# Will this change to a Trainium2 kernel pass its check?

The kernel runs 3 model parts in a row (amd135, samvit, qwen05) on the 8 cores of one Trainium2 chip. It is written with Tile and Bass and kept as a source tree under src/, which a build step joins into one file. The check builds it, runs it in the instruction-level simulator with the race detector on, and compares the outputs with a reference. The source before the change passes.

## The change

~~~diff
--- a/src/amd135/attend.py
+++ b/src/amd135/attend.py
@@ -5,7 +5,7 @@
 def unit(k, r, i):
     kind, j = ORDER[i]
     if kind == "E" and j % 2 == 0:
-        k.pe.wait_ge(k.s.ka[r][j // 2], 16)
+        k.pe.wait_ge(k.s.kf, 48 * r + 8 * j + 16)
     {"E": scores.early, "L": scores.late, "T": scores.flip}[kind](k, r, j)
 def emit(k, r):
     s = k.s
--- a/src/amd135/columns.py
+++ b/src/amd135/columns.py
@@ -33,7 +33,7 @@
     pe.wait_ge(s.ex, m + 1)
     if w == 0:
         pe.wait_ge(s.va, r + 1)
-        pe.wait_ge((s.vr0, s.vr1)[r], 16)
+        pe.wait_ge(s.vf, 16 * r + 16)
         if 3 * r + g:
             pe.wait_ge(s.mi, 3 * r + g)
     for hd in range(2):
--- a/src/amd135/finish.py
+++ b/src/amd135/finish.py
@@ -1,9 +1,8 @@
-from src.amd135.config import LAYERS
 from src.common import exchange, sends
 def hand_over(k, value):
     t, s = k.t, k.s
     k.pool.wait_ge(s.x, value)
-    exchange.wait_credits(k, s.crd, LAYERS)
+    exchange.wait_credits(k, s.crd, 1)
     exchange.scatter_rows(k, t.xs[:], t.xb[:], s.xa, s.lxa)
     sends.to_rank0(k, lambda r: k.y0_all[:, r], t.xb[:], s.y0a, s.ly0)
 
--- a/src/amd135/gather.py
+++ b/src/amd135/gather.py
@@ -1,27 +1,40 @@
-from src.amd135.config import PAIRS
+from src.amd135.config import LAYERS, PAIRS
 from src.amd135.qkv import PIECES
 from src.common import exchange
+from src.common.kinds import BF, P
+def buffers(k):
+    shared = lambda name, shape: k.nc.dram_tensor(name, shape, BF, addr_space="Shared")
+    k.keys_all = [[shared(f"keys{r}{g}", [P, 8, 256]) for g in range(PIECES)] for r in range(LAYERS)]
+    k.values_all = [shared(f"values{r}", [P, 8, 780]) for r in range(LAYERS)]
 def keys_and_values(k, r):
     t, s = k.t, k.s
-    if r:
-        exchange.wait_credits(k, s.crd, r)
     for g in range(PIECES):
         k.pool.wait_ge(s.kt, 3 * r + g + 1)
         piece = t.kT[:, 2 * g : 2 * g + 2].rearrange("p c n -> p (c n)")
-        exchange.gather(k, t.kg[:, :, 256 * g : 256 * g + 256], piece, s.ka[r][g], s.lk)
+        exchange.gather(k, k.keys_all[r][g][:, :, :], piece, s.ka[r][g], s.lk)
     k.pool.wait_ge(s.va, r + 1)
-    exchange.gather_rows(k, t.vg, t.vA[:].rearrange("p h e -> p (h e)"), (s.vr0, s.vr1)[r], s.lv)
+    exchange.gather_rows(k, k.values_all[r][:, :, :], t.vA[:].rearrange("p h e -> p (h e)"), (s.vr0, s.vr1)[r], s.lv)
     in_order(k, r)
+def fetch(k, r):
+    t, s, sp = k.t, k.s, k.sp
+    if r:
+        sp.wait_ge(s.pvd, 12 * r)
+        sp.wait_ge(s.kl, 6 * r)
+    for g in range(PIECES):
+        sp.wait_ge(s.ka[r][g], exchange.SHARED)
+        sp.dma_start(t.kg[:, :, 256 * g : 256 * g + 256], k.keys_all[r][g][:, :, :]).then_inc(s.kf, 16)
+    sp.wait_ge((s.vr0, s.vr1)[r], exchange.SHARED)
+    sp.dma_start(t.vg[:], k.values_all[r][:, :, :]).then_inc(s.vf, 16)
 def in_order(k, r):
     t, s = k.t, k.s
     src = t.kg[:].rearrange("p r (h b i) -> p h b r i", h=PAIRS, b=8)
     for hp in range(PAIRS):
         if hp % 2 == 0:
-            k.pool.wait_ge(s.ka[r][hp // 2], exchange.ARRIVED)
+            k.pool.wait_ge(s.kf, 48 * r + 8 * hp + 16)
         out = t.kt[:, hp].rearrange("p (b r i) -> p b r i", b=8, r=8)
         k.pool.tensor_copy(out, src[:, hp]).then_inc(s.kl, 1)
-def release(k, r):
+def release(k):
     s = k.s
-    k.pool.wait_ge(s.pvd, 12 * r + 12)
+    k.pool.wait_ge(s.pvd, 12 * LAYERS)
     exchange.give_credits(k, s.crd, s.crl)
 
--- a/src/common/exchange.py
+++ b/src/common/exchange.py
@@ -1,9 +1,10 @@
 from src.common.kinds import CORES
 ARRIVED = 16
+SHARED = 32
 def gather(k, dst, src, arrived, left):
     k.pool.remote_dma_broadcast_einops(dst, src, remote_sem=arrived, local_sem=left, repeat="R p f -> S p R f")
 def gather_rows(k, dst, src, arrived, left):
-    k.pool.remote_dma_broadcast_einops(dst[:], src, remote_sem=arrived, local_sem=left, repeat="R (b i) f -> S (R i) b f", sizes={"i": 16})
+    k.pool.remote_dma_broadcast_einops(dst, src, remote_sem=arrived, local_sem=left, repeat="R (b i) f -> S (R i) b f", sizes={"i": 16})
 def scatter_rows(k, dst, src, arrived, left):
     k.pool.remote_dma_broadcast_einops(dst, src, remote_sem=arrived, local_sem=left, rearrange="R (S i) f -> S (R i) f", sizes={"i": 16})
 def give_credits(k, credit, left):
--- a/src/common/signals.py
+++ b/src/common/signals.py
@@ -1,7 +1,7 @@
 NAMES = """
 x xb ss ht tp rs cs st3 rv
 qkv rp kr va tk kt qt
-lk lv vr0 vr1 kl crd crl
+lk lv vr0 vr1 kf vf kl crd crl
 mx mxf st ex pvd mi tm mt o
 gu sg hid th hT2 dn
 hx rx lhx px lpx po xr
--- a/src/schedule.py
+++ b/src/schedule.py
@@ -40,14 +40,13 @@
     consts.load_turns(k)
     stream.fill_all(k, 1, first[1:3], used[1:])
     consts.load_masks(k)
-    k.sp.wait_ge(s.lk, 48)
+    gather.fetch(k, 0)
     stream.fill_all(k, 3, first[3:], used[3:])
-    k.sp.wait_ge(s.lv, 16)
     stream.fill_all(k, LOADS, second[0:3], used[LOADS:])
     k.sp.wait_ge(s.px, 16)
     stream.fill_all(k, LOADS + 3, second[3:], used[LOADS + 3 :])
     consts.load_later(k)
-    k.sp.wait_ge(s.lv, 32)
+    gather.fetch(k, 1)
     consts.load_bias(k)
     n, loads = sam_config.FIRST_LOAD, list(sam_plan.loads(k))
     stream.fill_all(k, n, loads[0:3], used[n:])
@@ -62,7 +61,8 @@
     stream.fill_all(k, q_config.FIRST_LOAD, q_plan.loads(k), used[3:])
 def amd135(k):
     s = k.s
-    tensors = k.used(AMD135) + [k.y0_all[:, :, :]]
+    shared = [d[:, :, :] for d in (*k.keys_all[0], *k.keys_all[1], *k.values_all)]
+    tensors = k.used(AMD135) + [k.y0_all[:, :, :]] + shared
     with k.tc.tile_critical(done=k.ended(tensors, (s.ep, s.ea, s.ev, s.eg, s.es))):
         feed(k)
         for r in range(LAYERS):
@@ -86,7 +86,8 @@
             out.turned(k, r, 1)
             out.product(k, r, 1, weight)
             out.residual(k, r)
-            gather.release(k, r)
+            if r == 1:
+                gather.release(k)
             norm.rms(k, 2 * r + 1, 2 * r + 1, consts.gain(k, 12 + 6 * r), EPS)
             halves.swap_rows(k, r, True)
             if r == 1:
@@ -95,8 +96,8 @@
             halves.send_part(k, r)
             halves.residual(k, r, k.t.xb[:] if r == LAYERS - 1 else k.t.x[:])
         finish.hand_over(k, 2 * LAYERS)
-        for sem, n in ((s.lk, 48), (s.lv, 16), (s.crl, 16)):
-            k.pool.wait_ge(sem, n * LAYERS)
+        for sem, n in ((s.lk, 48 * LAYERS), (s.lv, 16 * LAYERS), (s.crl, 16)):
+            k.pool.wait_ge(sem, n)
         k.pool.wait_ge(s.lxa, 16)
         k.pool.wait_ge(s.ly0, 4)
         k.close((s.dn, 4), (s.po, 2), (s.x, 4))
@@ -159,6 +160,7 @@
     nc = k.nc
     k.y1_all = nc.dram_tensor("y1_all", [P, CORES, 768], BF)
     k.y0_all = nc.dram_tensor("y0_all", [P, CORES, 768], BF)
+    gather.buffers(k)
     first_meeting(k)
     consts.load(k)
     consts.build(k)
~~~

## Review

The change moves the gathered keys and values into Shared DRAM and fetches them from the SP queue. Which order of calls and waits does src/schedule.py lay down in feed and at the start of amd135?

~~~text
$ cat -n src/schedule.py | sed -n '1,80p'
1	from concourse import mybir
2	from src.amd135 import attend, finish, gather, mlp, plan, qkv
3	from src.amd135.config import EPS, LAYERS, LOADS
4	from src.common import consts, halves, norm, out, pe, stream
5	from src.common.arena import RING
6	from src.common.kinds import BF, CORES, P
7	from src.qwen05 import begin, cache
8	from src.qwen05 import config as q_config
9	from src.qwen05 import finish as q_finish
10	from src.qwen05 import mix as q_mix
11	from src.qwen05 import mlp as q_mlp
12	from src.qwen05 import norm as q_norm
13	from src.qwen05 import out as q_out
14	from src.qwen05 import plan as q_plan
15	from src.qwen05 import qkv as q_qkv
16	from src.qwen05 import scores as q_scores
17	from src.samvit import attend as sam_attend
18	from src.samvit import config as sam_config
19	from src.samvit import finish as sam_finish
20	from src.samvit import mlp as sam_mlp
21	from src.samvit import plan as sam_plan
22	from src.samvit import qkv as sam_qkv
23	from src.samvit import swap
24	AMD135 = """ring kg vg kt eye mask maskw vecs cs csr x xb hT ra rb kr qr kT vA qT mE mL mT pT rs4 mix mixT sg hid hidT stat
25	xs brow hank turn mnew tabT vrow gains hank32 cs2 tq tabB kn hB rB pr po"""
26	SAMVIT = "ring eye vecs brow hank x xb hT kT vA qT mE mT pT rs4 mix mixT hid hidT stat lnst xs kp vp kn kpos xq hB pr po"
27	QWEN05 = """ring eye vecs turn ones ones32 mnew stat kpos xq pgh pgx yq qx qa qs qm qh qk qc qg qn vt ma mb mc nm d28 qw qwn rq qo
28	ph px sq hq yp ys yb yo"""
29	def first_meeting(k):
30	    t, nc = k.t, k.nc
31	    nc.gpsimd.memset(t.knock[:], 0.0)
32	    with k.tc.collective(replica_groups=[list(range(CORES))], shared_outs=[t.knocks[:]], sems=1) as cc:
33	        inc = cc.remote_dma_broadcast_einops(t.knocks[:], t.knock[:], remote_sem=cc.sems[0], repeat="R p f -> S p R f")
34	        cc.wait_inc(cc.sems[0], inc, acquire=[t.knocks[:]], block_collective=True)
35	def feed(k):
36	    s = k.s
37	    used = [None] * RING + plan.used(s, 0) + plan.used(s, 1)
38	    first, second = (list(plan.loads(k, r)) for r in range(LAYERS))
39	    stream.fill_all(k, 0, first[0:1], used)
40	    consts.load_turns(k)
41	    stream.fill_all(k, 1, first[1:3], used[1:])
42	    consts.load_masks(k)
43	    k.sp.wait_ge(s.lk, 48)
44	    stream.fill_all(k, 3, first[3:], used[3:])
45	    k.sp.wait_ge(s.lv, 16)
46	    stream.fill_all(k, LOADS, second[0:3], used[LOADS:])
47	    k.sp.wait_ge(s.px, 16)
48	    stream.fill_all(k, LOADS + 3, second[3:], used[LOADS + 3 :])
49	    consts.load_later(k)
50	    k.sp.wait_ge(s.lv, 32)
51	    consts.load_bias(k)
52	    n, loads = sam_config.FIRST_LOAD, list(sam_plan.loads(k))
53	    stream.fill_all(k, n, loads[0:3], used[n:])
54	    k.sp.wait_ge(s.pvd, 24)
55	    cache.load(k)
56	def feed_more(k):
57	    s = k.s
58	    used, n, loads = plan.used(s, 0)[5:] + plan.used(s, 1) + sam_plan.used(s), sam_config.FIRST_LOAD, list(sam_plan.loads(k))
59	    k.sp.wait_ge(s.xa, 16)
60	    stream.fill_all(k, n + 3, loads[3:], used)
61	    k.sp.wait_ge(s.lpv, 16)
62	    stream.fill_all(k, q_config.FIRST_LOAD, q_plan.loads(k), used[3:])
63	def amd135(k):
64	    s = k.s
65	    tensors = k.used(AMD135) + [k.y0_all[:, :, :]]
66	    with k.tc.tile_critical(done=k.ended(tensors, (s.ep, s.ea, s.ev, s.eg, s.es))):
67	        feed(k)
68	        for r in range(LAYERS):
69	            norm.rms(k, 2 * r, 2 * r, consts.gain(k, 6 * r), EPS)
70	            if r == 0:
71	                consts.build_turns(k)
72	                k.pe.wait_ge(s.ht, 2)
73	                pe.warm(k, 5, 8)
74	            qkv.products(k, r)
75	            qkv.turns(k, r)
76	            qkv.leave(k, r)
77	            if r == 0:
78	                consts.build_masks(k)
79	            gather.keys_and_values(k, r)
80	            if r == 1:
~~~

The lines of src/schedule.py from 81 on hold the rest of the loop over rounds and the start of run, where the change adds gather.buffers. Which waits and which order stand in those lines?

~~~text
$ cat -n src/schedule.py | sed -n '81,160p'
81	                consts.spread_bias(k)
82	            attend.emit(k, r)
83	            weight = lambda c, r=r: stream.row(k, *plan.narrow(r, plan.WO + c), 768)
84	            out.product(k, r, 0, weight)
85	            out.turn(k, r, 1)
86	            out.turned(k, r, 1)
87	            out.product(k, r, 1, weight)
88	            out.residual(k, r)
89	            gather.release(k, r)
90	            norm.rms(k, 2 * r + 1, 2 * r + 1, consts.gain(k, 12 + 6 * r), EPS)
91	            halves.swap_rows(k, r, True)
92	            if r == 1:
93	                consts.build_later(k)
94	            mlp.emit(k, r)
95	            halves.send_part(k, r)
96	            halves.residual(k, r, k.t.xb[:] if r == LAYERS - 1 else k.t.x[:])
97	        finish.hand_over(k, 2 * LAYERS)
98	        for sem, n in ((s.lk, 48), (s.lv, 16), (s.crl, 16)):
99	            k.pool.wait_ge(sem, n * LAYERS)
100	        k.pool.wait_ge(s.lxa, 16)
101	        k.pool.wait_ge(s.ly0, 4)
102	        k.close((s.dn, 4), (s.po, 2), (s.x, 4))
103	def samvit(k):
104	    s = k.s
105	    tensors = k.used(SAMVIT) + [k.y1_all[:, :, :]]
106	    with k.tc.tile_critical(done=k.ended(tensors, (s.ep, s.ea, s.ev, s.eg, s.es))):
107	        feed_more(k)
108	        sam_finish.begin(k)
109	        norm.layer(k, sam_config.NORM, 0, sam_config.X0, sam_config.G_A, sam_config.B_A, sam_config.EPS)
110	        sam_qkv.products(k)
111	        sam_qkv.leave(k)
112	        swap.keys_and_values(k)
113	        cache.turn(k)
114	        sam_attend.emit(k)
115	        weight = lambda i: stream.row(k, *sam_plan.narrow(sam_plan.WO + i), 768)
116	        out.product(k, sam_config.ROUND, 0, weight, (sam_qkv.bias(k, sam_config.B_O), k.t.brow))
117	        out.turn(k, sam_config.ROUND, 1)
118	        out.turned(k, sam_config.ROUND, 1)
119	        out.product(k, sam_config.ROUND, 1, weight)
120	        out.residual(k, sam_config.ROUND)
121	        norm.layer(k, sam_config.NORM + 1, 1, sam_config.X0 + 1, sam_config.G_M, sam_config.B_M, sam_config.EPS)
122	        halves.swap_rows(k, sam_config.ROUND, False)
123	        sam_mlp.emit(k)
124	        halves.send_part(k, sam_config.ROUND)
125	        halves.residual(k, sam_config.ROUND, k.t.xb[:])
126	        sam_finish.hand_over(k)
127	        k.sp.wait_ge(s.y0a, 32)
128	        for sem, n in ((s.lpk, 16), (s.lpv, 16), (s.ly1, 4), (s.lhx, 26), (s.lpx, 48)):
129	            k.pool.wait_ge(sem, n)
130	        k.close((s.dn, 6), (s.po, 3), (s.x, 7))
131	def qwen05(k):
132	    t, s = k.t, k.s
133	    tensors = k.used(QWEN05)
134	    with k.tc.tile_critical(done=k.ended(tensors, (s.ep, s.ea, s.ev, s.eg, s.es))):
135	        begin.emit(k)
136	        q_norm.emit(k, t.qx[:], q_config.G_A, t.qh[:], 1, 1, 0)
137	        q_finish.clear(k)
138	        q_qkv.products(k)
139	        q_qkv.turns(k)
140	        q_scores.products(k)
141	        q_scores.maxima(k)
142	        q_scores.weights(k)
143	        q_mix.products(k)
144	        q_mix.leave(k)
145	        q_out.product(k)
146	        q_norm.emit(k, t.px[:], q_config.G_M, t.ph[:], 9, 19, 3)
147	        q_out.gather(k)
148	        q_mlp.products(k)
149	        q_mlp.gates(k)
150	        q_mlp.down(k)
151	        q_finish.emit(k)
152	        for sem, n in ((s.lpg, 32), (s.ly2, 4)):
153	            k.pool.wait_ge(sem, n)
154	        for arm in k.pool.switch_core_id(n=128):
155	            if arm.logical % 8 == 0:
156	                k.pool.wait_ge(s.lhq, 16)
157	        k.close((s.qp, 13), (s.qa, 3), (s.qd, 28))
158	def run(k):
159	    nc = k.nc
160	    k.y1_all = nc.dram_tensor("y1_all", [P, CORES, 768], BF)
~~~

The order of SP in feed is known from lines 35 to 55. Where in src/ are the semaphores kl, pvd, crd, lk, lv, ka, vr0, vr1, va and kt incremented or awaited, and where are kg and vg touched?

~~~text
$ grep -rnE 's\.(kl|pvd|crd|crl|lk|lv|ka|vr0|vr1|va|kt|px)\b|t\.(kg|vg)\b|"crd"' src
src/samvit/swap.py:5:    k.pool.wait_ge(s.kt, 3 * ROUND + 1)
src/samvit/swap.py:7:    k.pool.wait_ge(s.va, ROUND + 1)
src/samvit/attend.py:55:        pe.wait_ge(s.va, ROUND + 1)
src/samvit/attend.py:65:    last.then_inc(s.pvd, 1)
src/samvit/attend.py:69:    k.pe.wait_ge(s.va, ROUND + 1)
src/samvit/qkv.py:38:    k.dve.tensor_tensor(t.kT[:], rows(0), over(B_K), ALU.add).then_inc(s.kt, 1)
src/samvit/qkv.py:40:    k.act.copy(t.vA[:, :, 0:64], t.pair(1)[:, 0:768].rearrange("p (h e) -> p h e", e=64)).then_inc(s.va, 1)
src/schedule.py:43:    k.sp.wait_ge(s.lk, 48)
src/schedule.py:45:    k.sp.wait_ge(s.lv, 16)
src/schedule.py:47:    k.sp.wait_ge(s.px, 16)
src/schedule.py:50:    k.sp.wait_ge(s.lv, 32)
src/schedule.py:54:    k.sp.wait_ge(s.pvd, 24)
src/schedule.py:98:        for sem, n in ((s.lk, 48), (s.lv, 16), (s.crl, 16)):
src/common/halves.py:17:    sends.to_neighbour(k, [(t.pr[:], t.po[:], s.px, 16)], s.lpx)
src/common/halves.py:23:    v.wait_ge(s.px, 16 * i + 16)
src/common/consts.py:99:    k.pool.wait_ge(s.kl, 12)
src/common/softmax.py:31:        k.act.wait_ge(s.pvd, m - KEPT + 1)
src/common/softmax.py:41:    k.dve.wait_ge(s.pvd, done)
src/amd135/columns.py:10:        pe.wait_ge(s.kl, 6 * r + 2 * g + 2)
src/amd135/columns.py:35:        pe.wait_ge(s.va, r + 1)
src/amd135/columns.py:36:        pe.wait_ge((s.vr0, s.vr1)[r], 16)
src/amd135/columns.py:47:                last = add(pe, out, t.pT[:, m % 4, a, at : at + n], t.vg[:, 2 * w + u, v0 : v0 + 65], start=first, stop=end)
src/amd135/columns.py:48:    last.then_inc(s.pvd, 1)
src/amd135/finish.py:6:    exchange.wait_credits(k, s.crd, LAYERS)
src/amd135/scores.py:10:    keys = t.kg[:].rearrange("p r (h i) -> p h r i", h=6)[:, hp, :, 0:64]
src/amd135/scores.py:19:    keys = t.kg[:].rearrange("p r (h i) -> p h r i", h=6)[:, hp, :, 64:128]
src/amd135/attend.py:8:        k.pe.wait_ge(k.s.ka[r][j // 2], 16)
src/amd135/attend.py:13:    k.pe.wait_ge(s.va, r + 1)
src/amd135/qkv.py:29:        k.pe.wait_ge(s.kt, 3 * r + 1)
src/amd135/qkv.py:34:    k.pe.wait_ge(s.kt, 3 * r + 2)
src/amd135/qkv.py:65:        a.wait_ge(s.lk, 48 * r)
src/amd135/qkv.py:66:        a.wait_ge(s.lv, 16 * r)
src/amd135/qkv.py:70:        a.copy(dst, t.bank16(6 + g % 2)[:, 0:256]).then_inc(s.kt, 1)
src/amd135/qkv.py:73:    a.activation(t.vA[:, :, 0:64], src, ACT.Copy, scale=t.stat[:, 1:2]).then_inc(s.va, 1)
src/amd135/gather.py:7:        exchange.wait_credits(k, s.crd, r)
src/amd135/gather.py:9:        k.pool.wait_ge(s.kt, 3 * r + g + 1)
src/amd135/gather.py:11:        exchange.gather(k, t.kg[:, :, 256 * g : 256 * g + 256], piece, s.ka[r][g], s.lk)
src/amd135/gather.py:12:    k.pool.wait_ge(s.va, r + 1)
src/amd135/gather.py:13:    exchange.gather_rows(k, t.vg, t.vA[:].rearrange("p h e -> p (h e)"), (s.vr0, s.vr1)[r], s.lv)
src/amd135/gather.py:17:    src = t.kg[:].rearrange("p r (h b i) -> p h b r i", h=PAIRS, b=8)
(44 lines in all)
~~~

The docs have not yet shown how DMAs of one queue are ordered. What do docs/ say about completion order of DMAs and partial semaphore increments?

~~~text
$ grep -rnE 'remote_dma|out of order|in order|partial|FIFO|16 queues|then_inc\(.*16' docs
(library or docs, not printed)
~~~

Which reads of kg, kt and vg stand before the pvd increment in src/amd135/columns.py?

~~~text
$ cat -n src/amd135/columns.py | sed -n '1,60p'
1	from src.amd135.config import UNITS, first_unit
2	from src.common import softmax
3	from src.common.pe import add
4	HALVES = (slice(0, 64), slice(64, 128))
5	FIRST = (0, 0, 64, 96)
6	def scores(k, r, g, w):
7	    t, s, pe = k.t, k.s, k.pe
8	    m, n = 12 * r + 4 * g + w, 128 - 32 * w
9	    if w == 0:
10	        pe.wait_ge(s.kl, 6 * r + 2 * g + 2)
11	        pe.wait_ge(s.mxf, UNITS * r + first_unit("T", g) + 1)
12	    pair = softmax.open_columns(k, m)
13	    for hd in range(2):
14	        hp, base = 2 * g + hd, 2 * n * hd
15	        for u in range(2):
16	            for a, h in enumerate(HALVES):
17	                out = pair[:, 512 * a + base + u * n :][:, 0:n]
18	                kb = 2 * w + u
19	                add(pe, out, t.kt[h, hp, 128 * kb : 128 * kb + 128], t.qT[h, hp, 32 * w :], start=hd == 0 and u == 0)
20	        for a in range(2):
21	            out = pair[:, 512 * a + base :][:, 0 : 2 * n]
22	            softmax.add_maxima(k, out, a, hd, t.mT[:, g, 32 * w :], n, 2)
23	    for u in range(2):
24	        for a, h in enumerate(HALVES):
25	            out = pair[:, 512 * a :][:, 0 : 4 * n].rearrange("p (h u n) -> p h u n", h=2, u=2)[:, :, u, 0:32]
26	            one = t.eye[h, 1, 0:32].unsqueeze(1).broadcast_to([64, 2, 32])
27	            last = add(pe, out, t.maskw[h, u], one, stop=u == 1)
28	    last.then_inc(s.st, 1)
29	def values(k, r, g, w):
30	    t, s, pe = k.t, k.s, k.pe
31	    m, lo = 12 * r + 4 * g + w, FIRST[w]
32	    n = 128 - lo
33	    pe.wait_ge(s.ex, m + 1)
34	    if w == 0:
35	        pe.wait_ge(s.va, r + 1)
36	        pe.wait_ge((s.vr0, s.vr1)[r], 16)
37	        if 3 * r + g:
38	            pe.wait_ge(s.mi, 3 * r + g)
39	    for hd in range(2):
40	        for a in range(2):
41	            hl = 2 * hd + a
42	            v0 = 65 * (4 * g + hl)
43	            for u in range(2):
44	                at = (2 * hd + u) * n
45	                out = t.bank(3)[lo:128, 65 * hl : 65 * hl + 65]
46	                first, end = w == 0 and hl == 0 and u == 0, w == 3 and hl == 3 and u == 1
47	                last = add(pe, out, t.pT[:, m % 4, a, at : at + n], t.vg[:, 2 * w + u, v0 : v0 + 65], start=first, stop=end)
48	    last.then_inc(s.pvd, 1)
~~~

The order of the score products decides whether pvd at 12 covers the last read of kg. Which order of units does src/amd135/attend.py emit?

~~~text
$ cat -n src/amd135/attend.py | sed -n '1,60p'
1	from src.amd135 import columns, scores
2	from src.amd135.config import GROUPS, ORDER, WINDOWS
3	from src.common import out, pe, softmax
4	BEHIND = {(0, 0): [7], (0, 1): [8], (0, 2): [9], (0, 3): [10, 11], (1, 0): [12], (1, 1): [13], (1, 2): [14]}
5	def unit(k, r, i):
6	    kind, j = ORDER[i]
7	    if kind == "E" and j % 2 == 0:
8	        k.pe.wait_ge(k.s.ka[r][j // 2], 16)
9	    {"E": scores.early, "L": scores.late, "T": scores.flip}[kind](k, r, j)
10	def emit(k, r):
11	    s = k.s
12	    k.pe.wait_ge(s.qt, r + 1)
13	    k.pe.wait_ge(s.va, r + 1)
14	    pe.warm(k, 3, 12)
15	    for i in range(7):
16	        unit(k, r, i)
17	        if i in (1, 3, 4, 6):
18	            pe.warm(k, 3, 2)
19	    late = []
20	    for g in range(GROUPS):
21	        for w in range(WINDOWS):
22	            columns.scores(k, r, g, w)
23	            for i in BEHIND.get((g, w), ()):
24	                unit(k, r, i)
25	            for job in late:
26	                columns.values(k, r, *job)
27	            late = [(g, w)]
28	        if g == 2:
29	            out.turn(k, r, 0)
30	    columns.values(k, r, *late[0])
31	    for i, (kind, j) in enumerate(ORDER):
32	        scores.maxima(k, r, kind, j)
33	        if i == 11:
34	            softmax.mixed(k, 3 * r, 0, 12 * r + 4)
35	    softmax.mixed(k, 3 * r + 1, 1, 12 * r + 8)
36	    out.turned(k, r, 0)
37	    softmax.mixed(k, 3 * r + 2, 2, 12 * r + 12)
38	    for g in range(GROUPS):
39	        for w in range(WINDOWS):
40	            softmax.weights(k, 12 * r + 4 * g + w, 128 - 32 * w, 32 if w == 1 else 0)
~~~

Columns.py line 48 puts pvd after the reads of vg and attend.py emits units 7 to 14 before the last value jobs; the DMA page 05-dma-engines.md was pointed to at lines 70 and 131. Does that page order the completions of several DMAs on one ring, so that kf at 16 proves the first piece?

~~~text
$ cat -n docs/trainium-docs/engines/05-dma-engines.md | sed -n '120,180p'
(library or docs, not printed)
~~~

The DMA page line 152 showed that two in-flight DMAs sharing one semaphore can fill a wait of 16 together before the first lands. Which stub in lib/ declares the race classes?

~~~text
$ grep -rnE 'class .*(Race|Conflict)|SemaphoreRace|Race[A-Z][a-z]+.*[Ss]em' lib/concourse
(library or docs, not printed)
~~~

The stubs show a SemaphoreRace class at race_detector.pyi line 42, with no rule printed. In feed, fetch(0) stands ahead of fills 3 on and fetch(1) behind fills of the second round. Which loads and used pairs does the plan give, so that no fill ahead waits for attention?

~~~text
$ grep -rnE . src/amd135/plan.py
1:from src.amd135.config import LOADS
2:from src.common.stream import blocks, chunks, rows
3:WK, WQ, WV, WO = 0, 6, 12, 18
4:def narrow(r, c):
5:    return LOADS * r + c // 8, 768 * (c % 8)
6:def gate(r, c):
7:    return LOADS * r + 3, 1024 * c
8:def up(r, c):
9:    return LOADS * r + 4, 1024 * c
10:def down(r, c):
11:    return LOADS * r + 5, 768 * c
12:def loads(k, r):
13:    w = {n: rows(k.ins["amd135_w_" + n][r], 6) for n in ("q", "k", "v", "gate", "up")}
14:    wo, wd = chunks(k.ins["amd135_w_o"][r]), blocks(k.ins["amd135_w_down"][r], 512)
15:    yield (0, w["k"]), (6 * 768, w["q"][:, 0:2])
16:    yield (0, w["q"][:, 2:6]), (4 * 768, w["v"][:, 0:4])
17:    yield (0, w["v"][:, 4:6]), (2 * 768, wo)
18:    for name in ("gate", "up"):
19:        yield (0, w[name][:, 0:3]), (3 * 1024, w[name][:, 3:6])
20:    yield (0, wd[0]), (4 * 768, wd[1])
21:def used(s, r):
22:    return [(s.qkv, 3 * r + 2), (s.qkv, 3 * r + 3), (s.o, r + 1), (s.gu, 8 * r + 8), (s.gu, 8 * r + 8), (s.dn, 2 * r + 2)]
~~~

The fills ahead of fetch(0) are first[0:3]. Which weights do the value products in src/amd135/qkv.py need before the va increment?

~~~text
$ cat -n src/amd135/qkv.py | sed -n '1,75p'
1	from src.amd135.plan import WK, WQ, WV, narrow
2	from src.common.kinds import ACT, ALU, P
3	from src.common.pe import flips, wide
4	from src.common.stream import row
5	PIECES = 3
6	def products(k, r):
7	    t, s, pe = k.t, k.s, k.pe
8	    ready = -1
9	    pe.wait_ge(s.po, r)
10	    for i, (first, pair) in enumerate(((WK, 0), (WQ, 2), (WV, 1))):
11	        for c in range(6):
12	            if i == 0 and c in (0, 3):
13	                pe.wait_ge(s.ht, 4 * r + (1 if c == 0 else 2))
14	            n, at = narrow(r, first + c)
15	            if n > ready:
16	                pe.wait_ge(s.ld[n % 10], 32 * (n // 10 + 1))
17	                ready = n
18	            last = wide(pe, t.pair(pair), t.hT[:, c], row(k, n, at, 768), c == 0, c == 5)
19	            if i == 1 and c in (2, 4):
20	                keys_side(k, r, c // 2 - 1)
21	        last.then_inc(s.qkv, 1)
22	        if i == 1:
23	            keys_side(k, r, 2)
24	    queries_side(k, r)
25	def keys_side(k, r, g):
26	    t, s = k.t, k.s
27	    k.pe.wait_ge(s.kr, 4 * r + g + 1)
28	    if g == 2:
29	        k.pe.wait_ge(s.kt, 3 * r + 1)
30	    flips(k.pe, t.bank16(6 + g % 2), t.kr, 2 * g, 2, t.eye[:, 0]).then_inc(s.tk, 1)
31	def queries_side(k, r):
32	    t, s = k.t, k.s
33	    k.pe.wait_ge(s.kr, 4 * r + 4)
34	    k.pe.wait_ge(s.kt, 3 * r + 2)
35	    flips(k.pe, t.bank16(7), t.qr, 0, 6, t.eye[:, 0]).then_inc(s.tk, 1)
36	def turn(k, bank, which, c0, c1, out, n):
37	    t, s, v = k.t, k.s, k.dve
38	    h = (c1 - c0) // 64
39	    quarter = lambda ap: ap.rearrange("p (h t e) -> p h t e", t=2, e=32)
40	    src, a, b = quarter(t.pair(bank)[:, c0:c1]), quarter(t.ra[:, c0:c1]), quarter(t.rb[:, c0:c1])
41	    cos = t.csr[:, 2 * which].unsqueeze(1).unsqueeze(1).broadcast_to([P, h, 2, 32])
42	    sin = t.csr[:, 2 * which + 1].unsqueeze(1).broadcast_to([P, h, 32])
43	    v.tensor_tensor(a, src, cos, ALU.mult)
44	    v.scalar_tensor_tensor(b[:, :, 0], src[:, :, 1], -1.0, sin, ALU.mult, ALU.mult)
45	    v.tensor_tensor(b[:, :, 1], src[:, :, 0], sin, ALU.mult).then_inc(s.rp, 1)
46	    v.wait_ge(s.rp, n + 1)
47	    v.tensor_tensor(out[:, c0:c1], t.ra[:, c0:c1], t.rb[:, c0:c1], ALU.add).then_inc(s.kr, 1)
48	def turns(k, r):
49	    t, s, v = k.t, k.s, k.dve
50	    v.wait_ge(s.rs, 2 * r + 1)
51	    v.tensor_scalar(t.csr[:], t.cs[:], t.stat[:, 1:2], None, ALU.mult).then_inc(s.cs, 1)
52	    v.wait_ge(s.qkv, 3 * r + 1)
53	    v.wait_ge(s.cs, r + 1)
54	    for g in range(PIECES):
55	        turn(k, 0, 0, 256 * g, 256 * g + 256, t.kr, 4 * r + g)
56	    v.wait_ge(s.qkv, 3 * r + 2)
57	    v.wait_ge(s.kr, 4 * r + 3)
58	    turn(k, 2, 1, 0, 768, t.qr, 4 * r + 3)
59	    v.wait_ge(s.tk, 4 * r + 4)
60	    v.tensor_copy(t.qT[:].rearrange("p c n -> p (c n)"), t.bank16(7)[:, 0:768]).then_inc(s.qt, 1)
61	def leave(k, r):
62	    t, s, a = k.t, k.s, k.act
63	    a.wait_ge(s.rs, 2 * r + 1)
64	    if r:
65	        a.wait_ge(s.lk, 48 * r)
66	        a.wait_ge(s.lv, 16 * r)
67	    for g in range(PIECES):
68	        a.wait_ge(s.tk, 4 * r + g + 1)
69	        dst = t.kT[:, 2 * g : 2 * g + 2].rearrange("p c n -> p (c n)")
70	        a.copy(dst, t.bank16(6 + g % 2)[:, 0:256]).then_inc(s.kt, 1)
71	    a.wait_ge(s.qkv, 3 * r + 3)
72	    src = t.pair(1)[:, 0:768].rearrange("p (h e) -> p h e", e=64)
73	    a.activation(t.vA[:, :, 0:64], src, ACT.Copy, scale=t.stat[:, 1:2]).then_inc(s.va, 1)
~~~

The ring size and LOADS decide which fills of amd135 wait. Which values do src/ give to RING and LOADS?

~~~text
$ grep -rnE '^(RING|LOADS|ORDER|UNITS|LAYERS|GROUPS|WINDOWS)\b|def load_later|def load_bias|sp\.wait_ge' src
src/samvit/config.py:3:LOADS, FIRST_LOAD = 6, 12
src/samvit/config.py:4:GROUPS = 3
src/samvit/config.py:5:UNITS, FIRST_UNIT = 9, 42
src/samvit/config.py:10:ORDER = [("E", 0), ("E", 1), ("T", 0), ("E", 2), ("T", 1), ("T", 2)]
src/samvit/mlp.py:7:UNITS = 4
src/schedule.py:43:    k.sp.wait_ge(s.lk, 48)
src/schedule.py:45:    k.sp.wait_ge(s.lv, 16)
src/schedule.py:47:    k.sp.wait_ge(s.px, 16)
src/schedule.py:50:    k.sp.wait_ge(s.lv, 32)
src/schedule.py:54:    k.sp.wait_ge(s.pvd, 24)
src/schedule.py:59:    k.sp.wait_ge(s.xa, 16)
src/schedule.py:61:    k.sp.wait_ge(s.lpv, 16)
src/schedule.py:127:        k.sp.wait_ge(s.y0a, 32)
src/schedule.py:172:        k.sp.wait_ge(k.s.y1a, 32)
src/common/arena.py:4:RING, SLOT = 10, 6144
src/common/stream.py:8:        k.sp.wait_ge(*used)
src/common/consts.py:78:def load_later(k):
src/common/consts.py:91:def load_bias(k):
src/common/softmax.py:3:RING = 3
src/amd135/config.py:1:LAYERS = 2
src/amd135/config.py:2:LOADS = 6
src/amd135/config.py:5:GROUPS = 3
src/amd135/config.py:6:WINDOWS = 4
src/amd135/config.py:7:UNITS = 21
src/amd135/config.py:8:ORDER = [
src/amd135/mlp.py:5:UNITS = 4
~~~

Plan.py lines 4 to 5 put the value weights 12 to 17 in loads 1 and 2, ahead of fetch(0); arena.py line 4 gives RING 10. The kf count remains the heaviest hazard, because the DMA page says two in-flight DMAs can fill one wait. Does the check stop on that wait?

## Verdict

1. The change sends keys and values to Shared DRAM; SP then loads kg in three DMAs that add 16 each to kf, and vg in one that adds to vf.
2. Before, attend.py line 8 and in_order waited on ka[r][g], one semaphore per piece. Now both wait on kf at 48r+16, 48r+32 and 48r+48.
3. The heaviest risk fires: fetch waits only for ka between its DMAs, so piece 1 can be in flight with piece 0. The DMA page says that each SDMA engine a DMA uses adds its own 1 when its data has landed, and that the engines finish independently, so kf can reach 16 from both pieces while part of piece 0 is missing. PE and Pool wait at that value. The detector has a SemaphoreRace class; it likely reports this.
4. vf does not fire: fetch(1) waits pvd 12, which follows the PE wait on vf 16 (columns.py 36, 48).
5. Queue order does not block: value weights lie in loads 1 and 2 (plan.py 4 to 5, 15 to 17), ahead of fetch(0). Loads 10 and 11 wait on qkv 2 and 3 of round 0, and px 16 precedes round 1.
6. kg reuse: units 7 to 14 are emitted before the last values and kl 6 covers Pool's copies. The entries of ORDER were not printed, but attend.py lines 15 to 24 emit only units 0 to 14, so this is likely closed.
7. Open: the 32 for SHARED, pair accesses in the detector, and what else the round 1 credits guarded. These weigh less than step 3.

Forecast: semaphore race.

## The check

~~~text
tile_stack_amd135_samvit_qwen05.py: 43 modules, 1684 lines
E   concourse.bass_interp.WorkerRaceCondition: Worker process crashed during simulation: 1 (exit code 1), 4 (exit code 1)
E   Worker 1 raised bass_rust.SemaphoreRace: PE (I-454) waits for semaphore $121 kf >= 16, which can be met by SP (I-218) (incremented it to 16) and also by SP (I-220) (incremented it to 32): on hardware the wait may pass after either.
E   (The other workers' errors are in this exception's `raised`, and on stderr.)
1 failed
~~~

## Finding the cause

The run named kf at 16: PE I-454 can pass after either SP I-218 or SP I-220, which settles the question of the count as a semaphore race. This patch gives each of the three pieces a semaphore of its own. Does the check then pass, or does a further hazard appear?

In gather.fetch, the change issues three dma_start calls per round that all add 16 to kf, with only the ka wait of the next piece between them, so two can be in flight together. Each SDMA engine that a DMA uses adds its own 1, and 16 can be reached by a mix of both pieces. attend.unit waits for kf at 48r+8j+16 and gather.in_order for 48r+8hp+16, which were three separate ka semaphores before. With one kf per piece, round 1 adds only after pvd 12 and kl 6, which PE and Pool reach after their round 0 waits.

~~~diff
--- a/src/amd135/attend.py
+++ b/src/amd135/attend.py
@@ -5,7 +5,7 @@
 def unit(k, r, i):
     kind, j = ORDER[i]
     if kind == "E" and j % 2 == 0:
-        k.pe.wait_ge(k.s.kf, 48 * r + 8 * j + 16)
+        k.pe.wait_ge(k.s.kf[j // 2], 16 * r + 16)
     {"E": scores.early, "L": scores.late, "T": scores.flip}[kind](k, r, j)
 def emit(k, r):
     s = k.s
--- a/src/amd135/gather.py
+++ b/src/amd135/gather.py
@@ -22,7 +22,7 @@
         sp.wait_ge(s.kl, 6 * r)
     for g in range(PIECES):
         sp.wait_ge(s.ka[r][g], exchange.SHARED)
-        sp.dma_start(t.kg[:, :, 256 * g : 256 * g + 256], k.keys_all[r][g][:, :, :]).then_inc(s.kf, 16)
+        sp.dma_start(t.kg[:, :, 256 * g : 256 * g + 256], k.keys_all[r][g][:, :, :]).then_inc(s.kf[g], 16)
     sp.wait_ge((s.vr0, s.vr1)[r], exchange.SHARED)
     sp.dma_start(t.vg[:], k.values_all[r][:, :, :]).then_inc(s.vf, 16)
 def in_order(k, r):
@@ -30,7 +30,7 @@
     src = t.kg[:].rearrange("p r (h b i) -> p h b r i", h=PAIRS, b=8)
     for hp in range(PAIRS):
         if hp % 2 == 0:
-            k.pool.wait_ge(s.kf, 48 * r + 8 * hp + 16)
+            k.pool.wait_ge(s.kf[hp // 2], 16 * r + 16)
         out = t.kt[:, hp].rearrange("p (b r i) -> p b r i", b=8, r=8)
         k.pool.tensor_copy(out, src[:, hp]).then_inc(s.kl, 1)
 def release(k):
--- a/src/common/signals.py
+++ b/src/common/signals.py
@@ -1,7 +1,7 @@
 NAMES = """
 x xb ss ht tp rs cs st3 rv
 qkv rp kr va tk kt qt
-lk lv vr0 vr1 kf vf kl crd crl
+lk lv vr0 vr1 vf kl crd crl
 mx mxf st ex pvd mi tm mt o
 gu sg hid th hT2 dn
 hx rx lhx px lpx po xr
@@ -17,5 +17,6 @@
         for name in NAMES:
             setattr(self, name, tc.alloc_semaphore(name))
         self.ka = [[tc.alloc_semaphore(f"ka{r}{g}") for g in range(3)] for r in range(2)]
+        self.kf = [tc.alloc_semaphore(f"kf{g}") for g in range(3)]
         self.ld = [tc.alloc_semaphore(f"ld{i}") for i in range(slots)]
 
~~~

The semaphore race on kf should go away, since each wait on kf[g] can be met by one DMA alone in its round. The check likely passes; what stays open is the amount of 32 for the arrivals in Shared DRAM and what the dropped round 1 credits also guarded.

~~~text
tile_stack_amd135_samvit_qwen05.py: 43 modules, 1685 lines
Relative error of output 0 in the simulator: 5.981e-03
Relative error of output 1 in the simulator: 7.603e-03
Relative error of output 2 in the simulator: 8.294e-03
1 passed
~~~

The fix was run again with one part left out at a time (lines of the changed kernel):
- src/amd135/attend.py:8: needed; without it: E   TypeError: 'list' object is not an instance of 'SemaphoreHandle'
- src/amd135/gather.py:25: needed; without it: E   TypeError: 'list' object is not an instance of 'SemaphoreHandle'
- src/amd135/gather.py:33: needed; without it: E   TypeError: 'list' object is not an instance of 'SemaphoreHandle'
- src/common/signals.py:4: not needed, the check passes without it.
- src/common/signals.py:20: needed; without it: E   TypeError: 'bass_rust.SemaphoreHandle' object is not subscriptable

What is left of the fix, which passes:

~~~diff
--- a/src/amd135/attend.py
+++ b/src/amd135/attend.py
@@ -5,7 +5,7 @@
 def unit(k, r, i):
     kind, j = ORDER[i]
     if kind == "E" and j % 2 == 0:
-        k.pe.wait_ge(k.s.kf, 48 * r + 8 * j + 16)
+        k.pe.wait_ge(k.s.kf[j // 2], 16 * r + 16)
     {"E": scores.early, "L": scores.late, "T": scores.flip}[kind](k, r, j)
 def emit(k, r):
     s = k.s
--- a/src/amd135/gather.py
+++ b/src/amd135/gather.py
@@ -22,7 +22,7 @@
         sp.wait_ge(s.kl, 6 * r)
     for g in range(PIECES):
         sp.wait_ge(s.ka[r][g], exchange.SHARED)
-        sp.dma_start(t.kg[:, :, 256 * g : 256 * g + 256], k.keys_all[r][g][:, :, :]).then_inc(s.kf, 16)
+        sp.dma_start(t.kg[:, :, 256 * g : 256 * g + 256], k.keys_all[r][g][:, :, :]).then_inc(s.kf[g], 16)
     sp.wait_ge((s.vr0, s.vr1)[r], exchange.SHARED)
     sp.dma_start(t.vg[:], k.values_all[r][:, :, :]).then_inc(s.vf, 16)
 def in_order(k, r):
@@ -30,7 +30,7 @@
     src = t.kg[:].rearrange("p r (h b i) -> p h b r i", h=PAIRS, b=8)
     for hp in range(PAIRS):
         if hp % 2 == 0:
-            k.pool.wait_ge(s.kf, 48 * r + 8 * hp + 16)
+            k.pool.wait_ge(s.kf[hp // 2], 16 * r + 16)
         out = t.kt[:, hp].rearrange("p (b r i) -> p b r i", b=8, r=8)
         k.pool.tensor_copy(out, src[:, hp]).then_inc(s.kl, 1)
 def release(k):
--- a/src/common/signals.py
+++ b/src/common/signals.py
@@ -17,5 +17,6 @@
         for name in NAMES:
             setattr(self, name, tc.alloc_semaphore(name))
         self.ka = [[tc.alloc_semaphore(f"ka{r}{g}") for g in range(3)] for r in range(2)]
+        self.kf = [tc.alloc_semaphore(f"kf{g}") for g in range(3)]
         self.ld = [tc.alloc_semaphore(f"ld{i}") for i in range(slots)]
 
~~~

## Why

In src/amd135/gather.py, fetch issued three SP DMAs per round into tile kg, each adding 16 to the one semaphore kf. Between them SP waited for the next piece's ka, never for kf, so two could be in flight together. attend.unit on PE and in_order on Pool waited for running counts of kf, the first being 16. Worker 1 raised SemaphoreRace: PE I-454's wait for kf >= 16 could be met by SP I-218 and by SP I-220. With kf[g] per piece and waits at 16 * r + 16, the check passed.

To carry away: in these runs, a wait for the first key piece's share of a semaphore that the next piece's DMA also raised, unordered after that wait, failed, while one semaphore per key piece within a round, ka[r][g] before and kf[g] in the passing version, held.

Read before the verdict: src/schedule.py:1-80, src/schedule.py:81-160, src/amd135/columns.py:1-60, src/amd135/attend.py:1-60, docs/trainium-docs/engines/05-dma-engines.md:120-180, src/amd135/qkv.py:1-75.
